# Will this change to a Trainium2 kernel pass its check?

The kernel runs 3 model parts in a row (llama1b, internvit, internlm) on the 8 cores of one Trainium2 chip. It is written with Tile and Bass and kept as a source tree under src/, which a build step joins into one file. The check builds it, runs it in the instruction-level simulator with the race detector on, and compares the outputs with a reference. The source before the change passes.

## The change

~~~diff
--- a/src/orders.py
+++ b/src/orders.py
@@ -7,6 +7,6 @@
 LAYER2 = "r5 Q0 R3 / Q1"
 LAYER2B = """
     [ S0 D0 S1 v0 D1 c40 M0 c41 T0 S2 D2 M1 c42 T1 S3 D3 V0 M2 c43 T2 S4 D4 V1 X0 M3 c44 T3 V2 X1 W0 M4 V3 c45 T4 X2 W1 X3 c46 V4 W2
-    W3 X4 c47 W4 Y0 Y1 e0 r8 r9 N0 r12 P0 c52 c53 U0 c54 c55 ] G0 b1 U1 U2 Z0 y0 U3 Y2 b2 G1 / z0"""
+    W3 X4 c47 W4 Y0 Y1 r8 e0 N0 r9 r12 P0 c52 c53 U0 c54 c55 ] G0 b1 U1 U2 Z0 y0 U3 Y2 b2 G1 / z0"""
 LAST = "G2 G3 G4 K0 K1 K2 Z1 b3 K3 Z2 b4 J0 J1 O0 b5 O1 b6"
 
--- a/src/steps.py
+++ b/src/steps.py
@@ -51,16 +51,16 @@
     elif step == "A0":
         more(e, held, 1, e.at["o2", "got"])
     elif step == "B0":
-        more(e, held, 1, e.at["h0", "got"])
+        more(e, held, 2, e.at["h0", "got"])
         middle.load(e, pid, 1)
     elif step == "B1":
         more(e, held, len(held), e.at["h1", "got"])
     elif step == "W5":
         attention.send(e, 3)
-        e.pool.wait(e.stream.mark["w_up", 2])
+        e.pool.wait(e.stream.mark["w_gate", 4])
         attention.send(e, 4)
         attention.send(e, 5)
-        more(e, held, 4, e.at["o5", "got"])
+        more(e, held, 3, e.at["o5", "got"])
         through = [lane.last() for lane in (e.pe, e.act, e.dve, e.pool)]
         e.stream.join(12, *through)
         e.stream.join(13, *through)
@@ -85,9 +85,16 @@
 }
 TABLES = {"N0": GELU}
 def after_late(e, step):
+    probes = {"W4": ["o24"], "P0": ["h30", "h31a", "h31"], "J1": ["d41"]}
+    def probe():
+        for n in probes.get(step, ()):
+            sem, count = e.at[n, "got"]
+            for c in range(count - 14, count + 1, 2):
+                e.pool.eng.wait_ge(sem, c)
     halves = {"R": f"r{2 * int(step[1:]) + 1}"}.get(step[0], step)
     if halves in SENDS:
         SENDS[halves](e)
+    probe()
     if step in TABLES:
         e.nc.scalar.preload_act_table_set(TABLES[step])
     if step == "N0":
~~~

## Review

The diff changes src/steps.py in the early and late step handlers and, in src/orders.py, swaps e0 and r8 and puts N0 before r9. This look asks how src/steps.py defines more and what it does with held.

~~~text
$ cat -n src/steps.py | sed -n '1,80p'
1	from src.common import consts, rank0, vectors, warm
2	from src.internlm import down as lm_down
3	from src.internlm import fold as lm_fold
4	from src.internlm import front as lm_front
5	from src.internlm import tail as lm_tail
6	from src.internlm import up as lm_up
7	from src.internvit import attention as iv_attention
8	from src.internvit import down as iv_down
9	from src.internvit import fold as iv_fold
10	from src.internvit import front as iv_front
11	from src.internvit import middle as iv_middle
12	from src.internvit import project as iv_project
13	from src.internvit import tail as iv_tail
14	from src.internvit import up as iv_up
15	from src.llama import attention, early, front, hidden, middle, rotary, tail
16	EARLY = {
17	    "N": early.norm, "P": early.spread, "F": front.columns, "f": front.factors, "Q": front.project, "q": front.queries, "y": front.queries_first, "z": front.queries_last, "k": front.keys_values, "R": rotary.products,
18	    "h": rotary.sums, "H": rotary.heads, "S": attention.scores, "D": attention.maxima, "J": attention.maxima_first, "K": attention.maxima_last,
19	    "M": attention.max_rows, "T": attention.weights, "t": attention.mask, "V": attention.values, "X": attention.columns, "W": attention.output,
20	    "A": middle.residual, "C": middle.factors, "E": middle.scale, "B": middle.spread, "G": lambda e, j: hidden.run(e, 0, j), "I": lambda e, j: hidden.run(e, 1, j),
21	    "g": lambda e, j: hidden.gate(e, 0, j), "u": lambda e, j: hidden.up(e, 0, j), "p": lambda e, j: hidden.multiply(e, 0, j), "w": warm.keep,
22	    "a": lambda e, j: hidden.part(e, 0, j, "gate", range(8)), "b": lambda e, j: hidden.part(e, 0, j, "gate", range(8, 16)),
23	    "c": lambda e, j: hidden.part(e, 0, j, "up", range(8)), "d": lambda e, j: hidden.part(e, 0, j, "up", range(8, 16)), "s": lm_fold.run,
24	}
25	LATE = {
26	    "L": tail.left, "a": tail.sum_left, "n": iv_front.norm, "p": iv_front.spread, "R": lambda e, i: (tail.right(e, 2 * i), tail.right(e, 2 * i + 1)), "r": tail.right, "c": tail.right_piece, "Y": tail.sum_right,
27	    "Q": iv_project.run, "v": iv_project.value_rows, "S": iv_attention.scores, "D": iv_attention.maxima, "M": iv_attention.max_rows,
28	    "T": iv_attention.weights, "V": iv_attention.values, "X": iv_attention.columns, "W": iv_attention.output,
29	    "e": iv_middle.early, "N": iv_middle.norm, "P": iv_middle.spread, "U": iv_up.run, "G": iv_down.run, "Z": iv_tail.run,
30	    "b": rank0.part, "w": warm.keep, "s": lm_fold.run, "y": lm_front.norm, "z": lm_front.spread, "K": lm_up.run, "J": lm_down.run, "O": lm_tail.run,
31	}
32	EXP, LN_EXP, GELU = "exp_and_others", "natural_log_exp_and_others", "gelu_apprx_tanh_and_others"
33	def more(e, held, n, *marks):
34	    e.sp.wait(*marks)
35	    e.stream.want(*held[:n])
36	    del held[:n]
37	def after_early(e, step, pid, held):
38	    if step == "k0":
39	        consts.picker(e)
40	    elif step == "F2":
41	        rotary.load(e, 3, 6, e.nc.sync)
42	        vectors.load_biases(e)
43	        vectors.load_gains(e, [n for n in vectors.GAINS if n != "llama1b_g_a"], e.nc.sync)
44	        more(e, held, 1, e.at["hE", "got"])
45	        middle.load(e, pid, 0)
46	        more(e, held, 2)
47	    elif step == "Q2":
48	        consts.bias_rows(e)
49	    elif step == "W0":
50	        vectors.turn_biases(e)
51	    elif step == "A0":
52	        more(e, held, 1, e.at["o2", "got"])
53	    elif step == "B0":
54	        more(e, held, 1, e.at["h0", "got"])
55	        middle.load(e, pid, 1)
56	    elif step == "B1":
57	        more(e, held, len(held), e.at["h1", "got"])
58	    elif step == "W5":
59	        attention.send(e, 3)
60	        e.pool.wait(e.stream.mark["w_up", 2])
61	        attention.send(e, 4)
62	        attention.send(e, 5)
63	        more(e, held, 4, e.at["o5", "got"])
64	        through = [lane.last() for lane in (e.pe, e.act, e.dve, e.pool)]
65	        e.stream.join(12, *through)
66	        e.stream.join(13, *through)
67	    elif step == "I0":
68	        tail.clear(e)
69	        iv_fold.load(e, 0, [e.at["columns", 1]])
70	    elif step == "I3":
71	        iv_fold.run(e, 0)
72	        iv_fold.load(e, 1, [e.at["fold", 0]])
73	    elif step == "s1":
74	        iv_fold.run(e, 1)
75	    elif step == "s3":
76	        lm_fold.release(e, 0)
77	    elif step == "I7":
78	        e.at["hTB free"] = e.pe.last()
79	        e.nc.scalar.preload_act_table_set(LN_EXP)
80	SENDS = {
~~~

The diff adds probe in after_late of src/steps.py with waits that step from count minus 14 to count on the semaphore of e.at. This look asks what the rest of after_late does at N0, P0, J1 and W4 after the probe.

~~~text
$ cat -n src/steps.py | sed -n '80,140p'
80	SENDS = {
81	    "L2": lambda e: tail.send_left(e, 0), "L4": lambda e: tail.send_left(e, 1), "L5": lambda e: tail.send_left(e, 2),
82	    "b0": lambda e: tail.send_right(e, 0, 2), "r7": lambda e: tail.send_right(e, 2, 4), "r9": lambda e: tail.send_right(e, 4, 5),
83	    **{f"W{u}": lambda e, u=u: iv_attention.send(e, u, u + 1) for u in range(5)},
84	    "G0": lambda e: (iv_down.send(e, 0, 1), tail.send_right(e, 5, 7)), "G2": lambda e: iv_down.send(e, 1, 3), "G4": lambda e: iv_down.send(e, 3, 5),
85	}
86	TABLES = {"N0": GELU}
87	def after_late(e, step):
88	    halves = {"R": f"r{2 * int(step[1:]) + 1}"}.get(step[0], step)
89	    if halves in SENDS:
90	        SENDS[halves](e)
91	    if step in TABLES:
92	        e.nc.scalar.preload_act_table_set(TABLES[step])
93	    if step == "N0":
94	        e.exchange.credit("part2 free", [e.arena.h3Tb[:]], [e.at[o, "sent"] for o in ("o20", "o21", "o22", "o23", "o24")])
95	    if step == "L2":
96	        iv_front.ones(e)
97	        iv_fold.biases(e)
98	    elif step == "p1":
99	        lm_fold.release(e, 1, e.at["h21", "got"])
100	    elif step == "Q1":
101	        e.stream.release("w2_qkv", e.at["qkv2", 1])
102	    elif step == "c55":
103	        e.exchange.credit("hid free", [t[:] for t in (e.arena.h4T, e.arena.recv4a, e.arena.recv4b, e.arena.y4)], [e.at["down"]])
104	    elif step == "b2":
105	        lm_down.residual(e)
106	def run_early(e, order, pid, held):
107	    for step in order.split():
108	        EARLY[step[0]](e, int(step[1]))
109	        after_early(e, step, pid, held)
110	def run_late(e, order):
111	    for step in order.split():
112	        if step == "/":
113	            e.leave()
114	            continue
115	        if step in "[]":
116	            e.kept = e.banks.keep(1 if step == "[" else 0)
117	            continue
118	        LATE[step[0]](e, int(step[1:]))
119	        after_late(e, step)
~~~

The table SENDS at line 82 ties r9 to tail.send_right(e, 4, 5), so the swap moves that send behind the N0 credit at line 94; probe waits on e.pool.eng directly. This look asks how src/common/exchange.py sends, credits and counts, since e.exchange.credit points there.

~~~text
$ cat -n src/common/exchange.py | sed -n '1,75p'
1	from src.common.names import ALL
2	class Exchange:
3	    def __init__(self, e):
4	        self.e, self.first, self.sent = e, True, []
5	    def send(self, name, out, src, tensors, after, repeat=None, rearrange=None, **sizes):
6	        e = self.e
7	        got, sent = e.gate("got_" + name, tensors[:1]), e.gate("sent_" + name, tensors[1:])
8	        e.pool.wait(*after, *self.sent[:-3])
9	        extra = dict(bir_kernel_barrier=ALL) if self.first else {}
10	        self.first = False
11	        kind = dict(repeat=repeat) if repeat else dict(rearrange=rearrange)
12	        e.nc.gpsimd.remote_dma_broadcast_einops(out, src, remote_sem=got.sem, local_sem=sent.sem, sizes=sizes or None, **kind, **extra)
13	        e.at[name, "got"] = got.raise_by(16)
14	        e.at[name, "sent"] = sent.raise_by(e.nc.gpsimd.remote_dma_broadcast_local_sem_inc)
15	        self.sent.append(e.at[name, "sent"])
16	    def credit(self, name, buffers, after):
17	        e = self.e
18	        gate, said = e.gate("credit_" + name, []), e.gate("said_" + name, [])
19	        e.pool.wait(*after)
20	        word = e.nc.gpsimd.remote_sem_update_broadcast(gate.sem, said.sem, replica_group_size=8, release=buffers)
21	        e.at[name] = gate.raise_by(word.ins.remote_sem_inc())
22	        e.at[name, "sent"] = said.raise_by(word.ins.local_sem_inc())
~~~

Line 35 passes held to e.stream.want, and line 60 waits on e.stream.mark. This look asks where stream, held, want, the marks and the probed names o24, h30, h31a, h31 and d41 are defined and used over src.

~~~text
$ grep -rnE 'held|\.want\(|def want|\.mark\b|"(o24|h30|h31a|h31|d41)"|exchange\.(send|credit)|eng\.wait_ge' src
src/llama/tail.py:10:    return [(e.arena.hid[:, j, 128 * t : 128 * t + 128], w[:, j, :], e.stream.mark["w_down", q]) for j in range(8)]
src/llama/tail.py:20:    e.exchange.send(f"l{i}", a.recvL[:, lo:hi, :], a.partL[:, lo:hi, :], [a.recvL, a.partL], [e.at["left", hi, q] for q in range(2)], **rows.BY_ROWS)
src/llama/tail.py:25:        e.at["y0 clear"] = e.pool.mark(e.nc.gpsimd.memset(e.arena.y0[lo : lo + 32, 0:1024], 0.0))
src/llama/tail.py:37:        b.free = dve.mark(nc.vector.tensor_tensor(out=out[:, :, c, :], in0=pairs(b.f[rw, :]), in1=pairs(rows.half_of(a.x1, half)[rw, p]), op=OP.add))
src/llama/tail.py:60:        bank.free = e.at["right", n // 2, n % 2] = e.act.mark(e.act.copy(dst, bank.f, HALF))
src/llama/tail.py:65:    e.exchange.send(f"r{lo}", a.recvR[:, lo:hi, :], part[:, s : s + hi - lo, :], [a.recvR, part], after, **rows.BY_ROWS)
src/llama/front.py:11:    act.wait(e.stream.mark["x", t])
src/llama/front.py:12:    e.at["squared", t] = act.mark(nc.scalar.activation(out=a.junk[:], in_=x, func=AF.Square, scale=WIDTH**-0.5, accum_out=ss))
src/llama/front.py:20:    x, loaded = e.stream.tensor(("x", t))[:, 0:WIDTH], e.stream.mark["x", t]
src/llama/front.py:44:        pe.wait(ready, e.stream.mark["w_q", k // 8])
src/llama/front.py:53:    pe.wait(e.stream.mark["w_kv"])
src/llama/front.py:56:    e.at["qkv", t] = pe.mark(ins)
src/llama/front.py:64:    e.at["qk", t] = act.mark(nc.scalar.activation(out=a.qk[:, t % 2], in_=b.f[:, 0:320], func=AF.Copy, scale=rs))
src/llama/front.py:65:    b.free = e.at["v", t] = act.mark(nc.scalar.activation(out=a.v[:, t, 0, 0:64], in_=b.f[:, 320:384], func=AF.Copy, scale=rs))
src/llama/early.py:18:    squared = act.mark(nc.scalar.activation(out=a.xnE[ROWS, :], in_=a.xE[ROWS, :], func=AF.Square, scale=WIDTH**-0.5, accum_out=ss))
src/llama/early.py:27:        return dve.mark(nc.vector.tensor_tensor(out=a.hsE[:, :, k0 : k0 + 8], in0=src, in1=gain, op=OP.mult))
src/llama/early.py:29:    e.exchange.send("hE", a.hE[:], a.hsE[:].rearrange("p j k -> p (j k)"), [a.hE, a.hsE], [last], repeat="R p f -> S p R f")
src/llama/attention.py:26:    mix.output(e, C, t, view(e.stream.tensor("w_o"), [2, 2048]), part, [e.stream.mark["w_o"]], [e.at[f"o{t - 3}" if t > 2 else "hE", "sent"]])
src/llama/attention.py:35:    e.exchange.send(f"o{t}", dst[:, t % 3 : t % 3 + 1, :], a.part[:, t % 3 : t % 3 + 1, :], [dst, a.part], after, **BY_ROWS)
src/llama/middle.py:33:        b.free = dve.mark(nc.vector.tensor_tensor(out=pairs(x1[:, cols]), in0=pairs(b.f), in1=x[:, ps[j], 0:8], op=OP.add))
src/llama/middle.py:35:        e.at["squared1", half] = act.mark(nc.scalar.activation(out=a.junk[:, cols], in_=x1[:, cols], func=AF.Square, scale=WIDTH**-0.5, accum_out=sq[:, j : j + 1]))
src/llama/middle.py:41:        swapped = dve.mark(nc.vector.tensor_scalar(out=sq[lo : lo + 64, 2:4], in0=sq[lo ^ 64 : (lo ^ 64) + 64, 0:2], scalar1=EPS / 2, scalar2=None, op0=OP.add))
src/llama/middle.py:43:    total = dve.mark(nc.vector.tensor_reduce(out=a.small[:, 44:45], in_=sq, axis=AXIS.X, op=OP.add))
src/llama/middle.py:56:    loaded = [e.stream.mark["w_gate", 6]] if half else []
src/llama/middle.py:60:        e.exchange.send(name, dst[:, :, 384 * c : 384 * c + 384], a.hs[:, half, ks, :].rearrange("p k n -> p (k n)"), [dst, a.hs], [last, *loaded], repeat="R p f -> S p R f")
src/llama/hidden.py:7:    e.pe.wait(e.stream.mark[key])
src/llama/rotary.py:16:    e.at["crossed", t] = pool.mark(nc.gpsimd.tensor_tensor(out=rb[:, :, 32:64], in0=qk[:, :, 0:32], in1=sin.broadcast_to([128, 5, 32]), op=OP.mult))
src/llama/rotary.py:19:    e.at["straight", t] = dve.mark(nc.vector.tensor_tensor(out=pairs(ra[:]), in0=pairs(qk), in1=cos.unsqueeze(1).broadcast_to([128, 5, 2, 32]), op=OP.mult))
src/llama/rotary.py:25:    e.at["turned", t] = dve.mark(nc.vector.tensor_tensor(out=out[:, :, 32:64], in0=ra[:, :, 32:64], in1=rb[:, :, 32:64], op=OP.add))
src/llama/rotary.py:35:    b.free = e.at["heads", t] = dve.mark(nc.vector.tensor_copy(out=a.qkT[0:64, 2:5, here], in_=heads_of(b.b[64:128, 0:384])))
src/internvit/down.py:17:    after = [e.at["down2", hi - 1, q] for q in range(2)] + [e.at["h31", "got"] if lo else None]
src/internvit/down.py:18:    e.exchange.send(f"m{lo}", recv[:, at : at + hi - lo, :], a.partM[:, s : s + hi - lo, :], [recv, a.partM], after, **BY_ROWS)
src/internvit/tail.py:14:        b.free = e.at["y1", i] = e.at["y1", i, q] = dve.mark(nc.vector.tensor_tensor(out=a.y1[rw, cols[q]], in0=b.f[rows.home(rw, q), :], in1=a.x1b[rw, cols[q]], op=OP.add))
src/internvit/spread.py:13:            e.exchange.send(name, dst[:, :, part], src[:, ks, :].rearrange("p k n -> p (k n)"), [dst, src], [marks[-1][1], *after], repeat="R p f -> S p R f")
src/internvit/project.py:14:    e.pe.wait(e.stream.mark["w2_qkv"])
src/internvit/project.py:45:        marks.append(lane.mark(ins))
src/internvit/project.py:53:    b.free = e.at["v2"] = e.act.mark(e.act.copy(a.v2[:, :, :, 0:64], b.b[:, 0:640].rearrange("p (u h n) -> p u h n", u=5, h=2)))
src/internvit/front.py:19:        e.at["ones2"] = pool.mark(nc.gpsimd.memset(place, value))
src/internvit/fold.py:18:    dve.wait(*e.at["scale", i], e.stream.mark["w2_down"] if i else None)
src/internvit/fold.py:20:    dve.mark(nc.vector.tensor_tensor(out=w, in0=w, in1=a.flat[:].unsqueeze(1).broadcast_to([128, w.shape[1], 1024]), op=OP.mult))
(146 lines in all)
~~~

Exchange.send waits for sends older than the last three and raises got by 16, and the middle.py send of h1 waits on mark w_gate 6. This look asks where gate, raise_by, want, join, release, held and stream marks are set, and which waits use got.

~~~text
$ grep -rnE 'def (gate|raise_by|want|join|wait|leave|release|tensor|last|stream|credit|__init__)|held|\.want\(|\.join\(|^class |w_gate|w_up|"part2 free"|"got"\]' src
src/llama/tail.py:41:    e.at["y0", half] = outputs(e, ((1, 2), (3, 4, 5))[half], lambda t: e.arena.recvL[:, t - 1, :], half, 0, lambda t: e.at[f"l{(t - 1) // 2}", "got"])
src/llama/tail.py:64:    after = [e.at["right", hi - 1, q] for q in range(2)] + [e.at["l1", "got"]]
src/llama/tail.py:69:    e.at["y0 right", i] = outputs(e, ((0,), (0, 1, 2), (3, 4, 5))[i], lambda t: e.arena.recvR[:, t + side, :], i // 2, side, lambda t: e.at[PIECE_SEND[t + side], "got"])
src/llama/front.py:15:def release(e, t):
src/llama/front.py:37:    return early.turned(e, t, k), e.at["hE", "got"]
src/llama/front.py:61:            e.stream.join(slot, e.at["qkv", t])
src/llama/middle.py:27:    pieces = lambda j: [(64 * c + 16 * s, rows.folded(recv[:, s, :])[:, ps[j], c, :], e.at[f"o{3 * half + s}", "got"]) for s in range(3) for c in range(2)]
src/llama/middle.py:56:    loaded = [e.stream.mark["w_gate", 6]] if half else []
src/llama/hidden.py:8:    got = lambda k: e.at[f"h{half}" if k > 7 else f"h{half}a", "got"]
src/llama/hidden.py:13:def gate(e, half, j):
src/internvit/down.py:17:    after = [e.at["down2", hi - 1, q] for q in range(2)] + [e.at["h31", "got"] if lo else None]
src/internvit/tail.py:9:    todo = lambda q: [(rows.first_row(u + 1) ^ 64 * q, recv[:, u, cols[q]], e.at[name, "got"]) for u, name in pieces]
src/internvit/project.py:16:        e.pe.wait(e.at["h21a", "got"])
src/internvit/project.py:20:    e.pe.wait(e.at[f"h2{half}", "got"])
src/internvit/front.py:12:    sends = [(name, ks, [(*take, hs[:])], dst, hs, [e.at["l0", "got"]]) for name, ks in names.items()]
src/internvit/up.py:18:        e.pe.wait(e.at["h30", "got"], e.stream.mark["w2_up"])
src/internvit/up.py:27:        e.pe.wait(e.at["h31a", "got"])
src/internvit/up.py:32:    e.pe.wait(e.at["h31", "got"])
src/internvit/attention.py:20:    after = [e.at["2part", hi - 1, q] for q in range(2)] + [e.at["h21", "got"]]
src/internvit/middle.py:10:    pieces = lambda q: [(rows.first_row(u + 1), a.recv2[:, u, COLS[q]], e.at[name, "got"]) for u, name in PIECES]
src/internvit/middle.py:11:    sums = rows.parts(e, *((b, pieces(q), (a.biased, a.y0[:, COLS[q]], False)) for q, b in enumerate(banks)), late=[e.at["o24", "got"]])
src/internvit/middle.py:25:    sends += [(name, slice(4 * i, 4 * i + 4), rest, a.h3Tb, a.hs3b, [e.at["part2 free"]]) for i, name in enumerate(("h31a", "h31"))]
src/schedule.py:12:    e.stream.want(loads[0])
src/schedule.py:21:    e.stream.want(*loads[1 : plan.FIRST])
src/schedule.py:32:            held = start(e)
src/schedule.py:34:            steps.run_early(e, orders.ATTENTION1 + " " + orders.HIDDEN, pid, held)
src/schedule.py:44:            e.sp.wait(e.at["m3", "got"])
src/internlm/tail.py:5:    pe.wait(e.at["x4", "got"])
src/internlm/tail.py:7:    pe.wait(e.at[f"d4{side}", "got"])
src/internlm/fold.py:21:def release(e, c, *marks):
src/internlm/up.py:7:    e.pe.wait(e.at["h4", "got"])
src/common/rank0.py:50:    e.at[name, "got"], e.at[name, "sent"] = got.raise_by(arrivals), sent.raise_by(16 * len(pairs))
src/common/config.py:3:class Attention:
src/common/arena.py:3:class Arena:
src/common/arena.py:4:    def __init__(self, nc):
src/common/sections.py:6:    def leave():
src/common/banks.py:2:class Bank:
src/common/banks.py:3:    def __init__(self, ap):
src/common/banks.py:5:class Banks:
src/common/banks.py:6:    def __init__(self, nc):
(88 lines in all)
~~~

Those lines did not show the definitions of gate and raise_by, but src/schedule.py lines 12, 21 and 32 set held and the first loads. This look asks which loads held carries, in which order, and what stands around the early and late orders.

~~~text
$ cat -n src/schedule.py | sed -n '1,60p'
1	from concourse import mybir
2	from src import orders, steps
3	from src.common import consts, rank0, vectors, warm
4	from src.common.env import Env
5	from src.common.names import BF
6	from src.common.sections import section
7	from src.internlm import plan as lm_plan
8	from src.internvit import plan as iv_plan
9	from src.llama import early, plan, rotary
10	def start(e):
11	    loads = [*plan.loads(e.ins), *iv_plan.loads(e.ins), *lm_plan.loads(e.ins)]
12	    e.stream.want(loads[0])
13	    vectors.load_gains(e, ["llama1b_g_a"], e.nc.scalar)
14	    rotary.load(e, 0, 3, e.nc.scalar)
15	    early.load(e)
16	    warm.start(e, 12)
17	    e.nc.scalar.preload_act_table_set(steps.EXP)
18	    consts.fill(e)
19	    consts.fixed(e)
20	    e.sp.wait(e.at["queued"])
21	    e.stream.want(*loads[1 : plan.FIRST])
22	    return loads[plan.FIRST :]
23	def in_flight(*parts):
24	    return [way + part for way in ("got_", "sent_") for part in parts]
25	def run(tc, ins, outs):
26	    e = Env(tc, ins, outs)
27	    nc = tc.nc
28	    e.y = rank0.buffers(nc, BF)
29	    queues = {mybir.EngineType.SP, mybir.EngineType.Activation}
30	    with tc.manual_schedule(engines=queues):
31	        with section(e, "main", ["load31", "load32", "load33", *in_flight("r0", "r2")]):
32	            held = start(e)
33	            pid = nc.sync.partition_id()
34	            steps.run_early(e, orders.ATTENTION1 + " " + orders.HIDDEN, pid, held)
35	            steps.run_late(e, orders.HAND_OVER)
36	            steps.run_late(e, orders.LAYER2)
37	        rank0.store(e, nc.sync, pid, "y0a")
38	        with section(e, "layer2", in_flight("y0c", "h4", "x4")):
39	            steps.run_late(e, orders.LAYER2B)
40	        rank0.store(e, nc.sync, pid, "y0b")
41	        with section(e, "last", [f"got_{p}" for p in ("y1a", "y1b", "y2a", "y2b")], e.pool):
42	            e.dve.mark(nc.vector.memset(e.arena.small2[:, 60:61], 0.0))
43	            steps.run_late(e, orders.LAST)
44	            e.sp.wait(e.at["m3", "got"])
45	        rank0.store(e, nc.sync, pid, "y0c")
46	        rank0.store(e, nc.sync, pid, "y1a")
47	        rank0.store(e, nc.sync, pid, "y1b")
48	        for side in range(2):
49	            rank0.store_side(e, nc.sync, pid, side)
~~~

Those lines did not show how stream orders its loads or where gate, raise_by and rank0's sends begin. This look asks where src/common holds the stream, its gates and the w_gate and w_up pieces.

~~~text
$ grep -rnE 'gate = |\.gate =|raise_by = |FIRST|w_gate|w_up|w_down|Stream|d4\{|d4|wait_ge|import .*lib|concourse' src/common
src/common/rank0.py:1:from concourse.replica_groups import get_cc_xor_peer_info
src/common/rank0.py:37:            g.wait_ge(*mark)
src/common/stream.py:2:class Stream:
src/common/stream.py:19:            gate = self.gates[s]
src/common/stream.py:23:                    gate = e.gate(f"load{self.n:02d}b", [self.tensors[s]])
src/common/names.py:1:from concourse import mybir
src/common/lanes.py:16:                self.eng.wait_ge(*m)
src/common/vectors.py:20:        gate = e.gate(name, [e.arena.gains])
src/common/vectors.py:26:    gate = e.gate("biases", [rows])
src/common/env.py:6:from src.common.stream import Stream
src/common/env.py:17:        self.stream = Stream(self, self.arena.slots, NOW)
src/common/shards.py:6:    "llama1b_w_gate": COLS, "llama1b_w_up": COLS, "llama1b_w_down": ROWS,
src/common/shards.py:9:    "internvit_w_up": COLS, "internvit_b_up": (EIGHT,), "internvit_w_down": ROWS,
src/common/shards.py:10:    "internlm_w_gate": COLS, "internlm_w_up": COLS, "internlm_w_down": ROWS,
~~~

Lines 11 to 22 of src/schedule.py make held the loads from plan.FIRST on, and stream.py is in src/common. Open hazards: probe's waits below full count, the h0 and o5 loads, the w_gate 4 mark, and r9's send order. This look asks how the race detector judges waits on partial remote counts.

~~~text
$ grep -rnE '[Ss]emaphore race|semaphore.*(ambigu|partial|different increments|intermediate|unordered|not ordered)|(wait|increment)s?.*(race|racy|ambiguous)|could (meet|satisfy)|race.*(increment|wait)' docs
(library or docs, not printed)
~~~

The question about loads points to src/common/stream.py, whose line 19 takes a gate per slot. This look asks which waits a want sets on the load queue, and so whether two loads at h0 keep the order.

~~~text
$ cat -n src/common/stream.py | sed -n '1,70p'
1	SHARING = 26
2	class Stream:
3	    def __init__(self, e, tensors, now):
4	        self.e, self.tensors, self.gates = e, tensors, {}
5	        self.queue, self.free, self.slot_of, self.mark, self.n = [], [(s, ()) for s in range(now)], {}, {}, 0
6	        self.touched = set()
7	    def want(self, *loads):
8	        self.queue += loads
9	        self.feed()
10	    def feed(self):
11	        e = self.e
12	        while self.queue and self.free:
13	            key, parts = self.queue.pop(0)
14	            s, marks = self.free.pop(0)
15	            self.n += 1
16	            e.sp.wait(*marks)
17	            if self.n > SHARING or s not in self.gates:
18	                self.gates[s] = e.gate(f"load{self.n:02d}", [self.tensors[s]])
19	            gate = self.gates[s]
20	            how = {} if key[0] == "x" or key in ("w_q", "w_kv", "w_o") else dict(max_dma_last_dim=2048)
21	            for i, (out, src) in enumerate(parts(self.tensors[s])):
22	                if i and key == "w_q":
23	                    gate = e.gate(f"load{self.n:02d}b", [self.tensors[s]])
24	                e.nc.sync.dma_start(out=out, in_=src, **how).then_inc(gate.sem, 16)
25	                self.mark[key] = self.mark[key, i] = gate.raise_by(16)
26	            self.slot_of[key] = s
27	            self.touched.add(s)
28	    def tensor(self, key):
29	        self.touched.add(self.slot_of[key])
30	        return self.tensors[self.slot_of[key]]
31	    def release(self, key, *marks):
32	        self.free.append((self.slot_of[key], marks))
33	        self.feed()
34	    def join(self, slot, *marks):
35	        self.free.append((slot, marks))
36	        self.feed()
37	def view(slot, shape, at=0):
38	    n = 1
39	    for s in shape:
40	        n *= s
41	    names = "abcd"[: len(shape)]
42	    return slot[:, at : at + n].rearrange(f"p ({' '.join(names)}) -> p {' '.join(names)}", **dict(zip(names, shape)))
43	def features(w, k):
44	    return w.rearrange("(p k) n -> p k n", k=k)
45	def blocks(w):
46	    return w.rearrange("(k p) n -> p k n", p=128)
~~~

Lines 10 to 26 of stream.py show a fixed load order with marks traced earlier; the docs lines named no rule for partial counts. The other hazards stay open. This look asks how lib's simulator or detector treats a wait below a remote total, as exchange.py line 13 raises by 16.

~~~text
$ grep -rnE '[Ss]emaphore [Rr]ace|SemaphoreRace|sem_race|semaphore_race|different increment|in any order|which (increment|update)|not ordered with|ambiguous|race_detect\w*\b.*(sem|wait)|racy' lib/concourse
(library or docs, not printed)
~~~

The grep pointed to lib/concourse/race_detector.pyi line 42, which declares SemaphoreRace, without giving a rule. This look asks whether the stub says when a wait on a count below the total is reported.

~~~text
$ cat -n lib/concourse/race_detector.pyi | sed -n '1,80p'
(library or docs, not printed)
~~~

The stub lines did not give the rule for partial counts, and the part buffer behind r9 and the w_gate 4 mark stay open. This look asks whether docs/trainium-docs state what a wait below the total of several senders' increments means to the detector.

~~~text
$ grep -rnE 'SemaphoreRace|(partial|intermediate|full|lower|smaller) (semaphore )?(count|value|total)s?[^|]{0,120}(wait|sender|peer|core)|(sender|peer|core)s?.{0,80}(increment|arriv).{0,80}(any|which|whose|order)' docs/trainium-docs
(library or docs, not printed)
~~~

The docs page 05-dma-engines.md, line 152, speaks of the 16 completion increments of a single DMA: below 16 the value leaves open which of its bytes are there. Line 152 says nothing of increments by several cores. No line read gives the detector's rule for remote counts. Open as well are the part bytes behind r9 and the load positions. Does the changed kernel pass the check?

## Verdict

1. The change adds Pool waits on got of o24, h30, h31a, h31 and d41, moves one load from W5 to B0, replaces the w_up 2 wait by w_gate 4, and puts N0 before r9.
2. Heaviest risk: Exchange.send (exchange.py:12-13) broadcasts and raises got by 16, and existing readers such as internvit/up.py:18, 27 and 32 use that whole mark. probe waits at count-14, count-12 and so on up to count. Eight cores likely add 2 each, so the lower values can be reached by different senders' increments, with nothing ordering these. The closing wait for the full count comes after the partial ones and likely does not excuse them. The detector's rule was not read, so this is weighed as likely firing.
3. Loads: stream.py:12-16 takes the queue in order and waits for the marks of each free slot, so slot reuse likely stays guarded. Whether w_gate 4 exists at W5 was not read; open, lesser.
4. r9: SENDS (steps.py:82) sends after r9, now behind the credit of steps.py:94. That credit waits for sent marks of o20 to o24, which likely need no r9, so a deadlock is unlikely. The bytes and banks of part were not read; open, lesser.
5. Pool's waits for peers follow the sends at W4 (steps.py:83), so a deadlock is unlikely there. A semaphore race is the forecast.

Forecast: semaphore race.

## The check

~~~text
tile_stack_llama1b_internvit_internlm.py: 52 modules, 1658 lines
E   concourse.bass_interp.WorkerRaceCondition: Worker process crashed during simulation: 1 (exit code 1), 2 (exit code 1), 3 (exit code 1), 5 (exit code 1), 6 (exit code 1), 7 (exit code 1), 8 (exit code 1)
E   Worker 1 raised bass_rust.SemaphoreRace: core 6 (I-6277) increments semaphore 196:got_o24 from 2 to 4 and is ordered neither after Pool (I-6284)'s wait for it >= 2 nor after core 0 (I-6277) (incremented it to 2), which that wait counted: on hardware it may land first and be what that wait saw instead.
E   (The other workers' errors are in this exception's `raised`, and on stderr.)
1 failed
~~~

## Finding the cause

The changed kernel does not pass: SemaphoreRace on got_o24, where core 6's increment from 2 to 4 is unordered with core 0's and with Pool's wait for at least 2. This patch keeps one wait per name at the full count. Is a second fault left behind in the load positions, the w_gate 4 mark or r9's place?

The message names semaphore 196, got_o24: Pool instruction I-6284 waits for at least 2, core 0's increment brings it to 2, and core 6's increment from 2 to 4 is ordered neither after that increment nor after the wait. exchange.py line 12 broadcasts with this semaphore as remote_sem and line 13 records a rise of 16 for the whole exchange. The loop of probe in after_late, added to src/steps.py by the change, waits at count-14, count-12 and so on to count. The first value can be met by core 0's or core 6's increment, whichever lands first, so the wait does not identify a sender. The wait at the full count needs every increment recorded in the mark and leaves no such choice.

~~~diff
--- a/src/steps.py
+++ b/src/steps.py
@@ -89,8 +89,7 @@
     def probe():
         for n in probes.get(step, ()):
             sem, count = e.at[n, "got"]
-            for c in range(count - 14, count + 1, 2):
-                e.pool.eng.wait_ge(sem, c)
+            e.pool.eng.wait_ge(sem, count)
     halves = {"R": f"r{2 * int(step[1:]) + 1}"}.get(step[0], step)
     if halves in SENDS:
         SENDS[halves](e)
~~~

The check likely passes. The semaphore race on got_o24 should be gone, and the same cure covers h30, h31a, h31 and d41. The moved load, the w_gate 4 wait and the later r9 were not read to the end, so a further fault there remains possible.

~~~text
tile_stack_llama1b_internvit_internlm.py: 52 modules, 1657 lines
Relative error of output 0 in the simulator: 4.125e-03
Relative error of output 1 in the simulator: 5.474e-03
Relative error of output 2 in the simulator: 6.657e-03
1 passed
~~~

## Why

In src/steps.py the changed after_late made Pool wait on got semaphores at count-14, count-12 and so on up to count. The first run stopped with a SemaphoreRace on got_o24: core 6's increment from 2 to 4 was ordered neither after core 0's, which had brought it to 2, nor after Pool's wait for at least 2, so it might have met that wait instead. With one wait at count in place of the loop, and the rest of the change kept, the check passed. The runs do not show whether the partial waits on h30, h31a, h31 and d41 would fail by themselves. In these runs a Pool wait for 2 on got_o24, which several cores increment, failed, while waits for the full count that Exchange.send records held.

Read before the verdict: src/steps.py:1-80, src/steps.py:80-140, src/common/exchange.py:1-75, src/schedule.py:1-60, src/common/stream.py:1-70, lib/concourse/race_detector.pyi:1-80.
